# Will this change to a Trainium2 kernel pass its check?

The kernel runs 3 model parts in a row (bertl, olmo1, exaone) on the 8 cores of one Trainium2 chip. It is written with Tile and Bass and kept as a source tree under src/, which a build step joins into one file. The check builds it, runs it in the instruction-level simulator with the race detector on, and compares the outputs with a reference. The source before the change passes.

## The change

~~~diff
--- a/src/bertl/rows.py
+++ b/src/bertl/rows.py
@@ -15,9 +15,7 @@
     b, r = turn(plan.T_ROWS)
     k.pool.wait_ge(k.free[b], r + 1)
     k.pool.wait_ge(k.sem("r_o_n"), ARRIVED)
-    to_rank0(k, lambda rank: own(k, rank), k.t["y0_rows"][:], "r_y0")
-    k.act.wait_ge(k.free[b], r + 1)
-    k.act.dma_start(out=own(k, 0), in_=k.t["y0_rows"][:]).then_inc(k.sem("y0_own"), 16)
+    to_rank0(k, lambda rank: [(own(k, rank), k.t["y0_rows"][:])], "r_y0", "rows_sent")
 def own(k, rank):
     return k.dram["y0"].rearrange("(t s c) n -> s t c n", s=8, c=16)[rank]
 
--- a/src/common/arena.py
+++ b/src/common/arena.py
@@ -13,6 +13,7 @@
     "b_raw": (2656, [70, 128], BF),
     "scaled_bq": (2912, [128, 2], F32),
     "y0": (3072, [128, 8, 96], BF),
+    "rows_mine0": (6656, [128, 2, 512], BF),
     "prod": (3072, [64, 4, 8, 4], F32),
     "y0_rows": (4608, [96, 1024], BF),
     "trig": (6656, [128, 2, 512], BF),
@@ -85,6 +86,7 @@
     "sq2": (57344, [128, 2, 16, 32], BF),
     "hb": (59392, [128, 2, 16, 32], BF),
     "mix2": (48128, [128, 2, 512], BF),
+    "rows_mine1": (8192, [128, 2, 512], BF),
     "y1t": (51200, [128, 4, 16, 16], BF),
     "rows0": (53248, [128, 2048], BF),
     "rows1": (57344, [128, 2048], BF),
--- a/src/common/exchange.py
+++ b/src/common/exchange.py
@@ -4,16 +4,16 @@
 CREDIT = 16
 SENT = 16 * 4
 def route(logical):
-    rank = logical % CORES
-    return get_cc_xor_peer_info(logical, rank) if rank else None
-AT_RANK0 = sum(route(r).peer_dma_mask.bit_count() for r in range(1, CORES))
-def to_rank0(k, place, src, arrival):
+    return get_cc_xor_peer_info(logical, logical % CORES)
+AT_RANK0 = sum(route(r).peer_dma_mask.bit_count() for r in range(CORES))
+def to_rank0(k, parts, arrival, sent):
     for arm in k.pool.switch_core_id(n=128):
-        peer = route(arm.logical)
-        if peer:
-            k.pool.remote_dma(place(arm.logical % CORES), src, remote_sem=k.sem(arrival), local_sem=k.sem("rows_sent"), pid=peer.peer_pid,
-                              routing_id=peer.peer_routing_id, dma_engine_mask=peer.peer_dma_mask)
-            k.pool.sem_inc(k.sem(arrival), AT_RANK0)
+        rank, peer = arm.logical % CORES, route(arm.logical)
+        for out, src in parts(rank):
+            k.pool.remote_dma(out, src, remote_sem=k.sem(arrival), local_sem=k.sem(sent), pid=peer.peer_pid, routing_id=peer.peer_routing_id,
+                              dma_engine_mask=peer.peer_dma_mask)
+        if rank:
+            k.pool.sem_inc(k.sem(arrival), AT_RANK0 * len(parts(rank)))
 PAIR = 16
 def to_peer(k, out, src, arrival):
     for arm in k.pool.switch_core_id(n=128):
@@ -23,9 +23,7 @@
                           dma_engine_mask=peer.peer_dma_mask)
 def rows_sent(k, sends):
     for arm in k.pool.switch_core_id(n=128):
-        peer = route(arm.logical)
-        if peer:
-            k.pool.wait_ge(k.sem("rows_sent"), sends * peer.peer_dma_mask.bit_count())
+        k.pool.wait_ge(k.sem("rows_sent"), sends * route(arm.logical).peer_dma_mask.bit_count())
 def scatter(k, out, src, arrival, pattern, first=False, sent="sent"):
     return k.pool.remote_dma_broadcast_einops(out, src, remote_sem=k.sem(arrival), local_sem=k.sem(sent), rearrange=pattern,
                                               bir_kernel_barrier=GROUPS if first else None)
--- a/src/olmo1/reduce.py
+++ b/src/olmo1/reduce.py
@@ -15,22 +15,21 @@
     if t < 2:
         k.pool.wait_ge(*filled(k, work, base("red", t)))
         give_credit(k, f"r_o_credit{t}")
+def mine(k, t):
+    return k.t[f"rows_mine{t // 2}"][:, t % 2, :]
 def rows(k, t):
+    for_this = base("rows", t, ring=1)
+    b, r = turn(for_this)
     k.pe.wait_ge(*emptied(k, work, base("red", t)))
-    dst = k.t[f"rows{t}"][:16, :]
-    for z in range(2):
-        u = base("rows", t, ring=1) + z
-        b, r = turn(u)
-        k.pe.wait_ge(k.free[b], r)
-        for m in range(8):
-            last = k.pe.transpose(half_words(k, b)[:16, m * 128 : m * 128 + 128], k.t["y1t"][:, t, 8 * z + m, :], k.tab["ident"])
-        last.then_inc(k.ready[b])
-        engine = (k.act, k.dve)[z]
-        engine.wait_ge(*filled(k, turn, u))
-        out, src = dst[:, z * 1024 : z * 1024 + 1024], half_words(k, b)[:16, :]
-        copy = k.act.copy(out, src) if z == 0 else k.dve.tensor_copy(out, src)
-        copy.then_inc(k.free[b])
-        k.pool.wait_ge(*emptied(k, turn, u))
-    k.pool.sem_inc(k.sem(f"rows_own{t}"), 1)
-    to_rank0(k, lambda rank: k.t[f"rows{t}"][16 * rank : 16 * rank + 16, :], dst, f"r_y1_{t}")
+    k.pe.wait_ge(k.free[b], r)
+    for a in range(4):
+        for g in range(4):
+            out = half_words(k, b)[32 * g : 32 * g + 16, a * 128 : a * 128 + 128]
+            last = k.pe.transpose(out, k.t["y1t"][:, t, 4 * g + a, :], k.tab["ident"])
+    last.then_inc(k.ready[b])
+    k.dve.wait_ge(*filled(k, turn, for_this))
+    k.dve.tensor_copy(mine(k, t), half_words(k, b)[:, :512]).then_inc(k.free[b])
+    k.pool.wait_ge(*emptied(k, turn, for_this))
+    parts = [(slice(512 * g, 512 * g + 512), mine(k, t)[32 * g : 32 * g + 16, :]) for g in range(4)]
+    to_rank0(k, lambda rank: [(k.t[f"rows{t}"][16 * rank : 16 * rank + 16, c], src) for c, src in parts], f"r_y1_{t}", "rows_sent")
 
--- a/src/order.py
+++ b/src/order.py
@@ -20,7 +20,7 @@
 LAST += [("red", 2), ("rows", 2), ("fin",), ("fin_norm",), ("red", 3), ("rows", 3), ("fin_rows",)]
 ORDER = MIDDLE + LAST
 USES = {"scores": (1, 0, 0), "weigh": (0, 0, 0), "turned": (0, 1, 0), "mix": (0, 0, 1), "op": (1, 0, 0), "sum": (1, 0, 0), "mean": (0, 0, 1), "scale": (0, 0, 1)}
-USES |= {"keys": (0, 1, 0), "gate": (1, 0, 0), "up": (0, 0, 0), "down": (1, 0, 0), "red": (1, 0, 0), "rows": (0, 2, 0), "hand_over": (0, 0, 0)}
+USES |= {"keys": (0, 1, 0), "gate": (1, 0, 0), "up": (0, 0, 0), "down": (1, 0, 0), "red": (1, 0, 0), "rows": (0, 1, 0), "hand_over": (0, 0, 0)}
 USES |= {"project": (2, 0, 0), "head_norm": (1, 0, 0), "rotate": (1, 0, 0), "score": (1, 0, 2), "weights": (0, 1, 0), "mix3": (2, 0, 0), "mixed": (1, 0, 0)}
 USES |= {"o3": (1, 0, 0), "x31": (1, 0, 0), "x31_norm": (1, 0, 0), "gu3": (1, 0, 0), "d3": (1, 0, 0), "fin": (1, 0, 0), "fin_norm": (1, 0, 0), "fin_rows": (0, 2, 0)}
 BASE = {}
--- a/src/schedule.py
+++ b/src/schedule.py
@@ -55,10 +55,8 @@
                     nc.sync.dma_start(out=outs[2][:, :], in_=k.t["y2_rows"][:])
                 nc.sync.dma_start(out=outs[1][t * 128 : t * 128 + 128, :], in_=k.t[f"rows{t}"][:])
 def finished(k):
-    ends = {f"rows{t}": (k.sem(f"r_y1_{t}"), AT_RANK0) for t in range(4)} | {"y2_rows": (k.sem("y2_done"), 1)}
-    done = {(k.sem("r_y0"), AT_RANK0): [k.dram["y0"][:, :]], (k.sem("y0_own"), 16): [k.dram["y0"][:, :]], (k.sem("end"), 1): [k.psum[:]]}
-    for t in range(4):
-        done[k.sem(f"rows_own{t}"), 1] = [k.t[f"rows{t}"][:]]
+    ends = {f"rows{t}": (k.sem(f"r_y1_{t}"), 4 * AT_RANK0) for t in range(4)} | {"y2_rows": (k.sem("y2_done"), 1)}
+    done = {(k.sem("r_y0"), AT_RANK0): [k.dram["y0"][:, :]], (k.sem("end"), 1): [k.psum[:]]}
     kin = {n: arena.kin(k, n) for n in ends}
     for name, tensor in k.t.items():
         end = ends.get(name) or next((ends[n] for n in kin if name in kin[n]), (k.sem("end"), 1))
@@ -129,6 +127,6 @@
         k.pool.wait_ge(k.sem(f"o_mid_sent{t}"), 16)
         k.pool.wait_ge(k.sem(f"o_sent{t}"), 16)
     k.pool.wait_ge(k.sem("pair_sent"), 32)
-    rows_sent(k, 5)
+    rows_sent(k, 1 + 4 * 4)
     k.pool.sem_inc(k.sem("end"), 1)
 
~~~

## Review

The change reroutes the row exchange through remote_dma for every rank, adds two rows_mine tiles to the arena, and removes the rows_own and y0_own semaphores. How are the tiles in src/common/arena.py placed, and which entries overlap the offsets 6656 and 8192 where rows_mine0 and rows_mine1 are to lie?

~~~text
$ cat -n src/common/arena.py | sed -n '1,80p'
1	from src.common.kit import BF, F32
2	SLOTS, SLOT = 15, 8192
3	CONST, RING = 0, 11264
4	WORK = RING + SLOTS * SLOT
5	END = WORK + 78592
6	SIZE = {BF: 2, F32: 4}
7	CONSTANTS = {
8	    "tab": (0, [128, 560], BF),
9	    "ones_f": (1248, [128, 128], F32),
10	    "ones_h": (1760, [128, 2, 128], BF),
11	    "eps": (2272, [128, 2], F32),
12	    "b_vec": (2304, [128, 70], F32),
13	    "b_raw": (2656, [70, 128], BF),
14	    "scaled_bq": (2912, [128, 2], F32),
15	    "y0": (3072, [128, 8, 96], BF),
16	    "prod": (3072, [64, 4, 8, 4], F32),
17	    "y0_rows": (4608, [96, 1024], BF),
18	    "trig": (6656, [128, 2, 512], BF),
19	    "o_vec": (8704, [128, 32], F32),
20	    "e_vec": (8832, [128, 32], F32),
21	    "e_gain": (8960, [128, 2], F32),
22	    "turn": (8992, [128, 3, 128], F32),
23	    "mean64": (10528, [128, 128], F32),
24	    "hid3": (11040, [128, 4, 16], BF),
25	    "one_col": (11168, [128, 1], F32),
26	}
27	BERTL = {
28	    "tab_f": (53248, [128, 560], F32),
29	    "xb": (0, [128, 3, 1024], BF),
30	    "xo": (8704, [96, 1024], BF),
31	    "xt": (10752, [128, 8, 384], BF),
32	    "xot": (16896, [128, 8, 96], BF),
33	    "q": (18432, [128, 2, 384], BF),
34	    "k": (19968, [128, 2, 384], BF),
35	    "v": (21504, [128, 3, 256], BF),
36	    "p": (23040, [128, 4, 384], BF),
37	    "pt0": (26112, [128, 2, 3, 384], BF),
38	    "pt1": (53248, [128, 2, 3, 384], BF),
39	    "stat": (30720, [128, 3, 12], F32),
40	    "mix": (30880, [128, 8, 2, 3, 16], BF),
41	    "mixr": (32416, [128, 8, 96], BF),
42	    "x1": (33952, [128, 8, 96], F32),
43	    "sq": (37024, [128, 8, 96], BF),
44	    "rstd": (38560, [128, 2, 96], F32),
45	    "h1": (39328, [128, 8, 96], BF),
46	    "x1n": (40864, [128, 8, 96], F32),
47	    "hid": (43936, [128, 2, 16, 96], BF),
48	    "h1_peer": (10752, [128, 8, 96], BF),
49	    "y_peer": (12288, [128, 8, 96], BF),
50	    "y_part": (68608, [128, 8, 96], BF),
51	    "y": (50080, [128, 8, 96], F32),
52	}
53	OLMO1 = {
54	    "nt": (0, [128, 8, 8, 64], BF),
55	    "nord": (8192, [128, 8, 512], BF),
56	    "ab": (16384, [128, 2, 2, 512], BF),
57	    "diag_g": (18432, [128, 16, 128], BF),
58	    "q2": (20480, [128, 2, 512], BF),
59	    "k2": (22528, [128, 2, 512], BF),
60	    "v2": (24576, [128, 4, 256], BF),
61	    "p2": (26624, [128, 4, 512], BF),
62	    "pt2": (30720, [128, 2, 1280], BF),
63	    "n0": (53248, [128, 8, 64], F32),
64	    "n0_sq": (55296, [128, 8, 64], BF),
65	    "nb": (56320, [128, 8, 64], BF),
66	    "root2": (50176, [128, 2, 64], F32),
67	    "o_raw": (57856, [32, 128], BF),
68	    "trig_raw": (58112, [128, 2, 4, 2, 64], BF),
69	    "fsum": (60416, [128, 2, 96], F32),
70	    "stat2": (50688, [128, 3, 8], F32),
71	    "part_o0": (16384, [128, 2048], BF),
72	    "part_o1": (8192, [128, 2048], BF),
73	    "recv_o0": (39936, [128, 2048], BF),
74	    "recv_o1": (44032, [128, 2048], BF),
75	    "recv_o2": (61440, [128, 2048], BF),
76	    "recv_o3": (65536, [128, 2048], BF),
77	    "ht0": (0, [128, 8, 16, 32], BF),
78	    "ht1": (8192, [128, 8, 16, 32], BF),
79	    "hid2": (16384, [128, 8, 256], BF),
80	    "gate": (20480, [128, 2, 256], F32),
~~~

What stands in the rest of src/common/arena.py: the remaining offsets and the kin function that decides which tiles share an end?

~~~text
$ cat -n src/common/arena.py | sed -n '81,160p'
81	    "recv": (22528, [128, 2, 2048], BF),
82	    "part": (30720, [128, 2048], BF),
83	    "x2": (35840, [128, 16, 64], F32),
84	    "c2": (53248, [128, 2, 16, 32], F32),
85	    "sq2": (57344, [128, 2, 16, 32], BF),
86	    "hb": (59392, [128, 2, 16, 32], BF),
87	    "mix2": (48128, [128, 2, 512], BF),
88	    "y1t": (51200, [128, 4, 16, 16], BF),
89	    "rows0": (53248, [128, 2048], BF),
90	    "rows1": (57344, [128, 2048], BF),
91	    "rows2": (0, [128, 2048], BF),
92	    "rows3": (4096, [128, 2048], BF),
93	    "kt": (61440, [128, 8, 1024], BF),
94	    "ones_g": (77824, [128, 128], F32),
95	}
96	EXAONE = {
97	    "dup": (61440, [128, 2, 3, 128], F32),
98	    "cs_raw": (64512, [1, 2, 32], BF),
99	    "cs": (64640, [1, 2, 128], F32),
100	    "e_raw": (65664, [32, 128], BF),
101	    "gain_raw": (65920, [2, 2, 64], BF),
102	    "turn_sin": (66176, [128, 3, 128], F32),
103	    "x3e": (39936, [128, 8, 256], BF),
104	    "o3e": (44032, [128, 8, 256], BF),
105	    "qf": (48128, [128, 3, 16], F32),
106	    "qf_sq": (48320, [128, 48], F32),
107	    "root3": (48512, [128, 2, 48], F32),
108	    "qr": (48896, [128, 5, 16], BF),
109	    "qp": (49056, [128, 4, 2, 8, 4], BF),
110	    "stat3": (50688, [128, 8], F32),
111	    "vn": (51072, [16, 64], BF),
112	    "d3e": (61440, [128, 8, 256], BF),
113	    "p3": (65536, [128, 1024], BF),
114	    "pt3": (67584, [128, 8, 128], BF),
115	    "diag": (69632, [128, 4, 64], F32),
116	    "mix3": (72704, [128, 64], F32),
117	    "mix3e": (72960, [128, 4, 64], BF),
118	    "mt3": (73472, [128, 2, 16], BF),
119	    "sq3": (73536, [128, 16, 16], F32),
120	    "part3": (74560, [128, 16], F32),
121	    "t3": (74624, [128, 16, 16], F32),
122	    "x31": (75648, [128, 16, 16], F32),
123	    "x31b": (76672, [128, 16, 16], BF),
124	    "o3m": (77184, [128, 256], BF),
125	    "d3m": (65536, [128, 256], BF),
126	    "y2": (66048, [128, 16, 16], BF),
127	    "y2_rows": (68608, [16, 2048], BF),
128	    "gate3": (78336, [128, 4, 16], F32),
129	    "one_row": (67712, [1, 128], F32),
130	}
131	def kin(k, name):
132	    found, todo = {name}, [name]
133	    while todo:
134	        lo, hi = k.span[todo.pop()]
135	        todo += (new := {n for n, (a, b) in k.span.items() if a < hi and lo < b} - found)
136	        found |= new
137	    return found
138	def place(k):
139	    nc = k.nc
140	    base = (nc.sbuf_base + 31) // 32 * 32
141	    slab = nc.alloc_sbuf_tensor("slab", [128, END // 4], F32)
142	    areas = [(CONST, RING, CONSTANTS), (WORK, END, BERTL), (WORK, END, OLMO1), (WORK, END, EXAONE)]
143	    areas.append((RING, WORK, {f"slot{i}": (i * SLOT, [128, SLOT // 2], BF) for i in range(SLOTS)}))
144	    for start, end, plan in areas:
145	        for name, (at, shape, dtype) in plan.items():
146	            size = SIZE[dtype]
147	            for n in shape[1:]:
148	                size *= n
149	            assert start + at + size <= end, name
150	            k.span[name] = (start + at, start + at + size)
151	            k.t[name] = nc.alloc_sbuf_tensor_at(name, shape, dtype, offset=base + start + at)
~~~

The lines of src/common/arena.py show rows_mine0 on the bytes of trig in the constants area and rows_mine1 inside ht1, nord and part_o1 of the work area, beside rows3. The change edits finished in src/schedule.py. What modules, output DMAs and ends does the first part of that file set?

~~~text
$ cat -n src/schedule.py | sed -n '1,80p'
1	from concourse import mybir
2	from src.bertl import attention as b_attention
3	from src.bertl import ffn as b_ffn
4	from src.bertl import loads as b_loads
5	from src.bertl import norm_a as b_norm_a
6	from src.bertl import norm_m as b_norm_m
7	from src.bertl import oproj as b_oproj
8	from src.bertl import plan as b_plan
9	from src.bertl import qkv as b_qkv
10	from src.bertl import rows as b_rows
11	from src.bertl import turn_x as b_turn_x
12	from src.bertl.config import OWN, PEER, VEC_ROWS
13	from src.bertl.config import VECTORS as B_VECTORS
14	from src.bertl.config import tensors as b_tensors
15	from src.common import arena, banks, constants, stream
16	from src.common.exchange import ARRIVED, AT_RANK0, SENT, rows_sent
17	from src.common.kit import BF, CORES, Kit
18	from src.exaone import ffn as e_ffn
19	from src.exaone import final as e_final
20	from src.exaone import keys as e_keys
21	from src.exaone import loads as e_loads
22	from src.exaone import project_out as e_out
23	from src.exaone import query as e_query
24	from src.exaone import setup as e_setup
25	from src.exaone import softmax as e_softmax
26	from src.exaone import values as e_values
27	from src.olmo1 import attention as o_attention
28	from src.olmo1 import down as o_down
29	from src.olmo1 import fold as o_fold
30	from src.olmo1 import gate_up as o_gate_up
31	from src.olmo1 import handoff as o_handoff
32	from src.olmo1 import loads as o_loads
33	from src.olmo1 import norm_m as o_norm_m
34	from src.olmo1 import oproj as o_oproj
35	from src.olmo1 import plan as o_plan
36	from src.olmo1 import qkv as o_qkv
37	from src.olmo1 import reduce as o_reduce
38	from src.olmo1 import trig as o_trig
39	from src.olmo1.config import tensors as o_tensors
40	from src.order import ORDER
41	def run(tc, ins, outs):
42	    k = Kit(tc, ins, outs)
43	    nc = tc.nc
44	    arena.place(k)
45	    banks.place(k)
46	    pid = k.sp.partition_id()
47	    k.dram["y0"] = nc.dram_tensor("y0_rows_dram", [768, 1024], BF)
48	    with tc.tile_critical(name="layers", done=finished(k)):
49	        body(k, pid)
50	    for arm in tc.SwitchCoreId([mybir.EngineType.SP], n=128):
51	        if arm.logical % CORES == 0:
52	            nc.sync.dma_start(out=outs[0][:, :], in_=k.dram["y0"][:, :])
53	            for t in range(4):
54	                if t == 3:
55	                    nc.sync.dma_start(out=outs[2][:, :], in_=k.t["y2_rows"][:])
56	                nc.sync.dma_start(out=outs[1][t * 128 : t * 128 + 128, :], in_=k.t[f"rows{t}"][:])
57	def finished(k):
58	    ends = {f"rows{t}": (k.sem(f"r_y1_{t}"), AT_RANK0) for t in range(4)} | {"y2_rows": (k.sem("y2_done"), 1)}
59	    done = {(k.sem("r_y0"), AT_RANK0): [k.dram["y0"][:, :]], (k.sem("y0_own"), 16): [k.dram["y0"][:, :]], (k.sem("end"), 1): [k.psum[:]]}
60	    for t in range(4):
61	        done[k.sem(f"rows_own{t}"), 1] = [k.t[f"rows{t}"][:]]
62	    kin = {n: arena.kin(k, n) for n in ends}
63	    for name, tensor in k.t.items():
64	        end = ends.get(name) or next((ends[n] for n in kin if name in kin[n]), (k.sem("end"), 1))
65	        done.setdefault(end, []).append(tensor[:])
66	    return done
67	def body(k, pid):
68	    constants.fetch(k)
69	    constants.fetch_rows(k, k.act, k.t["b_raw"], [b_tensors(k)[n] for n in B_VECTORS], "b_vec_in")
70	    k.pool.wait_ge(k.sem("full1"), 32)
71	    constants.fetch_rows(k, k.pool, k.t["o_raw"], [o_tensors(k)[n] for n in ("g_a", "g_m")], "o_vec_in")
72	    o_loads.fetch_small(k)
73	    e_loads.fetch_small(k)
74	    loads = b_loads.weight_loads(k) + o_loads.weight_loads(k, e_loads.keys(k)) + e_loads.weight_loads(k)
75	    stream_loads(k, loads, pid)
76	    bertl(k)
77	    olmo1(k)
78	    for step in ORDER:
79	        STEPS[step[0]](k, *step[1:])
80	    end(k)
~~~

The arena lines give the overlaps of both new tiles. What list of steps does src/order.py hold, and how do USES and BASE count the ring uses of the rows step?

~~~text
$ cat -n src/order.py | sed -n '1,60p'
1	from src.olmo1 import plan
2	def attention():
3	    ops = [("op", t, n) for t in range(2) for n in range(4)]
4	    out = []
5	    for i in range(13):
6	        out += [("scores", i)] * (i < 8) + [("weigh", i - 1)] * (1 <= i < 9) + [("turned", i - 3)] * (3 <= i < 11)
7	        if i == 8:
8	            out += [("mix", 0, 0), ("mix", 0, 1)]
9	        out += ops[2 * (i - 9) : 2 * (i - 8)] if i > 8 else []
10	    return out + [("mix", 1, 0), ("mix", 1, 1)]
11	def ops(t):
12	    return [("op", t, n) for n in range(4)]
13	MIDDLE = attention() + ops(2) + ops(3) + [("sum", 0), ("sum", 1), ("mean", 0), ("scale", 0)]
14	MIDDLE += [("sum", 2), ("sum", 3), ("mean", 1), ("keys", 0), ("keys", 1), ("scale", 1), ("keys", 2), ("keys", 3)]
15	G = [[(z, 1, i) for z in ("gate", "up")] for i in range(8)]
16	D = [[("down", t, n) for n in range(4)] for t in range(4)]
17	LAST = [(z, 0, i) for i in range(8) for z in ("gate", "up")] + D[0] + D[1] + [("red", 0), ("hand_over",), *G[0], ("rows", 0), *G[1], G[2][0]]
18	LAST += [("project",), G[2][1], ("head_norm",), G[3][0], ("rotate",), G[3][1], ("score",), G[4][0], ("red", 1), G[4][1], ("weights",), ("rows", 1), ("mix3",)]
19	LAST += [*G[5], ("mixed",), ("o3",), *G[6], *G[7], D[2][0], ("x31",), D[2][1], ("x31_norm",), *D[2][2:], ("gu3",), D[3][0], ("d3",), *D[3][1:]]
20	LAST += [("red", 2), ("rows", 2), ("fin",), ("fin_norm",), ("red", 3), ("rows", 3), ("fin_rows",)]
21	ORDER = MIDDLE + LAST
22	USES = {"scores": (1, 0, 0), "weigh": (0, 0, 0), "turned": (0, 1, 0), "mix": (0, 0, 1), "op": (1, 0, 0), "sum": (1, 0, 0), "mean": (0, 0, 1), "scale": (0, 0, 1)}
23	USES |= {"keys": (0, 1, 0), "gate": (1, 0, 0), "up": (0, 0, 0), "down": (1, 0, 0), "red": (1, 0, 0), "rows": (0, 2, 0), "hand_over": (0, 0, 0)}
24	USES |= {"project": (2, 0, 0), "head_norm": (1, 0, 0), "rotate": (1, 0, 0), "score": (1, 0, 2), "weights": (0, 1, 0), "mix3": (2, 0, 0), "mixed": (1, 0, 0)}
25	USES |= {"o3": (1, 0, 0), "x31": (1, 0, 0), "x31_norm": (1, 0, 0), "gu3": (1, 0, 0), "d3": (1, 0, 0), "fin": (1, 0, 0), "fin_norm": (1, 0, 0), "fin_rows": (0, 2, 0)}
26	BASE = {}
27	_at = (plan.W_END, plan.T_END, plan.L_END)
28	for _step in ORDER:
29	    BASE[_step] = _at
30	    _at = tuple(x + y for x, y in zip(_at, USES[_step[0]]))
31	def base(*step, ring=0):
32	    return BASE[step][ring]
~~~

What do red and rows in src/olmo1/reduce.py do before the change, and which credits and waits guard rows0 to rows3?

~~~text
$ cat -n src/olmo1/reduce.py | sed -n '1,40p'
1	from src.common.banks import emptied, filled, half_words, turn, work
2	from src.common.exchange import ARRIVED, give_credit, to_rank0
3	from src.common.kit import ALU
4	from src.order import base
5	def run(k, t):
6	    b, r = work(base("red", t))
7	    k.pe.wait_ge(k.sem(f"r_o_part{t}"), ARRIVED)
8	    k.pe.wait_ge(k.free[b], r)
9	    for m in range(16):
10	        mm = k.pe.matmul(k.bank[b][:, m * 16 : m * 16 + 16], k.t["recv"][:, t % 2, m * 128 : m * 128 + 128], k.tab["sum16"], start=True, stop=True)
11	    mm.then_inc(k.ready[b])
12	    k.dve.wait_ge(k.ready[b], r + 1)
13	    ps = k.bank[b][:, :256].rearrange("p (m c) -> p m c", m=16)
14	    k.dve.tensor_tensor(k.t["y1t"][:, t], ps, k.t["x2"][:, :, t * 16 : t * 16 + 16], ALU.add).then_inc(k.free[b])
15	    if t < 2:
16	        k.pool.wait_ge(*filled(k, work, base("red", t)))
17	        give_credit(k, f"r_o_credit{t}")
18	def rows(k, t):
19	    k.pe.wait_ge(*emptied(k, work, base("red", t)))
20	    dst = k.t[f"rows{t}"][:16, :]
21	    for z in range(2):
22	        u = base("rows", t, ring=1) + z
23	        b, r = turn(u)
24	        k.pe.wait_ge(k.free[b], r)
25	        for m in range(8):
26	            last = k.pe.transpose(half_words(k, b)[:16, m * 128 : m * 128 + 128], k.t["y1t"][:, t, 8 * z + m, :], k.tab["ident"])
27	        last.then_inc(k.ready[b])
28	        engine = (k.act, k.dve)[z]
29	        engine.wait_ge(*filled(k, turn, u))
30	        out, src = dst[:, z * 1024 : z * 1024 + 1024], half_words(k, b)[:16, :]
31	        copy = k.act.copy(out, src) if z == 0 else k.dve.tensor_copy(out, src)
32	        copy.then_inc(k.free[b])
33	        k.pool.wait_ge(*emptied(k, turn, u))
34	    k.pool.sem_inc(k.sem(f"rows_own{t}"), 1)
35	    to_rank0(k, lambda rank: k.t[f"rows{t}"][16 * rank : 16 * rank + 16, :], dst, f"r_y1_{t}")
~~~

The order list places rows t after red t with three steps between for t of 0 and two for t of 1, and reduce.py imports the bank rings from src/common/banks.py. How many banks do turn and work cover, and what do half_words, filled and emptied return?

~~~text
$ cat -n src/common/banks.py | sed -n '1,50p'
1	from src.common.kit import BF, F32
2	WORK, TURN, HOLD = (0, 1, 2, 3), (4, 5), (6, 7)
3	def work(u):
4	    return WORK[u % 4], u // 4
5	def turn(u):
6	    return TURN[u % 2], u // 2
7	def hold(u):
8	    return HOLD[u % 2], u // 2
9	def place(k):
10	    k.psum = k.nc.alloc_psum_tensor("psum", [128, 4096], F32)
11	    k.bank = [k.psum[:, b * 512 : b * 512 + 512] for b in range(8)]
12	    k.ready = [k.sem(f"ready{b}") for b in range(8)]
13	    k.free = [k.sem(f"free{b}") for b in range(8)]
14	def half_words(k, b):
15	    return k.bank[b].bitcast(BF)
16	def keep_warm(k, b, n):
17	    for _ in range(n):
18	        k.pe.matmul(k.bank[b], k.tab["ident"], k.t["tab"][:, :512], start=True, stop=True)
19	def filled(k, ring, u):
20	    b, r = ring(u)
21	    return k.ready[b], r + 1
22	def emptied(k, ring, u):
23	    b, r = ring(u)
24	    return k.free[b], r + 1
~~~

The closing wait becomes 17 sends times the mask count, and rank 0 now sends to itself. Which lines of lib/concourse define get_cc_xor_peer_info and the peer masks?

~~~text
$ grep -rnE 'def get_cc_xor_peer_info|peer_dma_mask|def remote_dma\b|def remote_dma\(|dma_engine_mask' lib/concourse
(library or docs, not printed)
~~~

rows_mine0 lies on trig, and rows_mine1 on ht1, nord and part_o1. Which lines of src/ read or write these tiles by name, and which name ht, part_o, rows or y1t?

~~~text
$ grep -rnE '\"(trig|nord|ht0|ht1|xb|nt|y0_rows|o_vec|rows[0-9]|y1t)\"|f\"(ht|part_o|rows|r_o_credit|r_y1_)|\"ht|credit' src
src/olmo1/norm_m.py:20:    k.dve.tensor_tensor(c, c, over_tokens(k.t["o_vec"][:, GM : GM + 16], 32), ALU.mult).then_inc(k.sem("o_normed"))
src/olmo1/norm_m.py:26:    gather(k, k.t[f"ht{half}"][:].rearrange("p s m c -> p s (m c)"), k.t["hb"][:, half].rearrange("p m c -> p (m c)"), f"r_o_h{half}", "R p f -> S p R f")
src/olmo1/down.py:32:        k.pool.wait_ge(k.sem(f"r_o_credit{t - 2}"), CREDIT)
src/olmo1/trig.py:14:    k.dve.tensor_copy(k.t["trig"][:], out.rearrange("p (z c) -> p z c", z=2)).then_inc(k.free[b])
src/olmo1/reduce.py:2:from src.common.exchange import ARRIVED, give_credit, to_rank0
src/olmo1/reduce.py:14:    k.dve.tensor_tensor(k.t["y1t"][:, t], ps, k.t["x2"][:, :, t * 16 : t * 16 + 16], ALU.add).then_inc(k.free[b])
src/olmo1/reduce.py:17:        give_credit(k, f"r_o_credit{t}")
src/olmo1/reduce.py:20:    dst = k.t[f"rows{t}"][:16, :]
src/olmo1/reduce.py:26:            last = k.pe.transpose(half_words(k, b)[:16, m * 128 : m * 128 + 128], k.t["y1t"][:, t, 8 * z + m, :], k.tab["ident"])
src/olmo1/reduce.py:34:    k.pool.sem_inc(k.sem(f"rows_own{t}"), 1)
src/olmo1/reduce.py:35:    to_rank0(k, lambda rank: k.t[f"rows{t}"][16 * rank : 16 * rank + 16, :], dst, f"r_y1_{t}")
src/olmo1/handoff.py:21:    gather(k, k.t["nt"][:].rearrange("p s m c -> p s (m c)"), k.t["nb"][:].rearrange("p m c -> p (m c)"), "r_o_n", "R p f -> S p R f")
src/olmo1/fold.py:9:        k.dve.tensor_scalar(k.t["diag_g"][:, i, :], k.tab["ident"], k.t["o_vec"][:, GA + i : GA + i + 1], None, ALU.mult).then_inc(k.sem("o_diag"))
src/olmo1/qkv.py:11:    nat = k.t["nt"][:].rearrange("p s m (t c) -> p m t s c", t=4)
src/olmo1/qkv.py:41:        op = k.dve.tensor_tensor(k.t["ab"][:, i % 2, z, :], k.bank[b][:], k.t["trig"][:, z, :], ALU.mult)
src/olmo1/qkv.py:53:        k.dve.tensor_copy(k.t["nord"][:, m, :].rearrange("p (t s c) -> p t s c", t=4, s=8), nat[:, m]).then_inc(k.sem("o_nord"))
src/olmo1/qkv.py:58:        mm = k.pe.matmul(k.bank[b][:, :256], k.t["nord"][:, m, t * 128 : t * 128 + 128], w[:, m, :], start=m == 0, stop=m == 7)
src/olmo1/gate_up.py:14:    x = k.t[f"ht{half}"][:].rearrange("p s m (t c) -> p m t s c", t=2)
src/olmo1/oproj.py:22:    dst = k.t[f"part_o{t % 2}"][:, n * 512 : n * 512 + 512]
src/olmo1/oproj.py:30:    scatter(k, k.t[f"recv_o{t}"][:], k.t[f"part_o{t % 2}"][:], f"r_o_mid{t}", "R (S c) f -> S (R c) f", sent=f"o_mid_sent{t}")
src/bertl/rows.py:13:    k.dve.tensor_copy(k.t["y0_rows"][:], out[:96, :]).then_inc(k.free[b])
src/bertl/rows.py:18:    to_rank0(k, lambda rank: own(k, rank), k.t["y0_rows"][:], "r_y0")
src/bertl/rows.py:20:    k.act.dma_start(out=own(k, 0), in_=k.t["y0_rows"][:]).then_inc(k.sem("y0_own"), 16)
src/bertl/turn_x.py:12:            last = k.pe.transpose(out[:, m * 128 : m * 128 + 128], k.t["xb"][:, t, m::8], k.tab["ident"])
src/bertl/loads.py:24:        k.sp.dma_start(out=k.t["xb"][:, t, :], in_=x[bass.ds((pid // 4) * 384 + t * 128, 128), :]).then_inc(k.sem(f"b_x_in{t}"), 16)
src/schedule.py:56:                nc.sync.dma_start(out=outs[1][t * 128 : t * 128 + 128, :], in_=k.t[f"rows{t}"][:])
src/schedule.py:58:    ends = {f"rows{t}": (k.sem(f"r_y1_{t}"), AT_RANK0) for t in range(4)} | {"y2_rows": (k.sem("y2_done"), 1)}
src/schedule.py:61:        done[k.sem(f"rows_own{t}"), 1] = [k.t[f"rows{t}"][:]]
src/schedule.py:99:    constants.to_columns(k, k.t["o_raw"], k.t["o_vec"], 32, "o_vec_in", 32, o_plan.T_VEC)
src/schedule.py:127:    k.pool.wait_ge(k.sem("credits_out"), 32)
src/common/arena.py:17:    "y0_rows": (4608, [96, 1024], BF),
src/common/arena.py:18:    "trig": (6656, [128, 2, 512], BF),
src/common/arena.py:19:    "o_vec": (8704, [128, 32], F32),
src/common/arena.py:29:    "xb": (0, [128, 3, 1024], BF),
src/common/arena.py:54:    "nt": (0, [128, 8, 8, 64], BF),
src/common/arena.py:55:    "nord": (8192, [128, 8, 512], BF),
src/common/arena.py:77:    "ht0": (0, [128, 8, 16, 32], BF),
src/common/arena.py:78:    "ht1": (8192, [128, 8, 16, 32], BF),
src/common/arena.py:88:    "y1t": (51200, [128, 4, 16, 16], BF),
src/common/arena.py:89:    "rows0": (53248, [128, 2048], BF),
(46 lines in all)
~~~

The grep pointed to lib/concourse/replica_groups.py lines 536 and 551 for the peer record and its lookup. The tile accesses show trig read in qkv.py line 41 by the DVE. What does get_cc_xor_peer_info do for an exclusive-or of 0, where a core is its own peer?

~~~text
$ cat -n lib/concourse/replica_groups.py | sed -n '490,569p'
(library or docs, not printed)
~~~

Lines 551 to 565 of lib/concourse/replica_groups.py show that an exclusive-or of 0 passes the same physical core twice to the mask lookup, whose result those lines do not show. The copy now reads 128 PSUM partitions, of which the transposes fill 64. The ring lines of src/common/banks.py put turn on banks 4 and 5, so stale partitions there come from earlier turn uses. By order.py the keys step uses the turn ring before rows 0. In what format and over which partitions and bytes does src/exaone/keys.py fill its bank?

~~~text
$ cat -n src/exaone/keys.py | sed -n '1,50p'
1	from src.bertl import plan as first
2	from src.common.banks import half_words, turn
3	from src.common.stream import fetched, slot
4	from src.olmo1 import plan as before
5	from src.order import base
6	def early(k, j):
7	    transposes(k, j, first.T_KEYS + j - 4)
8	    if j == 4:
9	        k.act.wait_ge(k.sem("pair_sent"), 32)
10	    copy(k, j, first.T_KEYS + j - 4, k.act)
11	def run(k, j):
12	    transposes(k, j, base("keys", j, ring=1))
13	    copy(k, j, base("keys", j, ring=1), (k.act, k.dve)[j % 2])
14	def transposes(k, j, u):
15	    b, r = turn(u)
16	    s = slot(k, before.N_KEYS + j // 4).rearrange("p (b a d) -> p b a d", b=8, a=8)
17	    fetched(k, k.pe, before.N_KEYS + j // 4)
18	    k.pe.wait_ge(k.free[b], r)
19	    for half in range(2):
20	        for a in range(8):
21	            last = k.pe.transpose(half_words(k, b)[half * 64 : half * 64 + 64, a * 128 : a * 128 + 128], s[:, j % 4 * 2 + half, a, :], k.tab["ident"])
22	    last.then_inc(k.ready[b])
23	def copy(k, j, u, engine):
24	    b, r = turn(u)
25	    engine.wait_ge(k.ready[b], r + 1)
26	    done = k.act.copy(k.t["kt"][:, j, :], half_words(k, b)) if engine is k.act else k.dve.tensor_copy(k.t["kt"][:, j, :], half_words(k, b))
27	    done.then_inc(k.free[b])
~~~

The order list puts weights between rows 0 and rows 1 on the turn ring, so its bank is the one that rows 2 takes. In what format does src/exaone/softmax.py fill that bank?

~~~text
$ grep -rnE 'turn|half_words|transpose|bank\[|bitcast|def |copy' src/exaone/softmax.py
1:from src.common.banks import emptied, filled, half_words, hold, turn, work
6:def col(k, c):
7:    return k.t["stat3"][:, c : c + 1]
8:def score(k):
13:    k.pe.matmul(k.bank[b][:, :1], k.t["prod"][:].rearrange("p g b h -> p (g b h)"), k.t["one_col"][:64, :], start=True, stop=True).then_inc(k.ready[b])
20:                mm = k.pe.matmul(k.bank[b][32 * g : 32 * g + 32, :], q, k.t["kt"][:, 2 * g + jj, z * 512 : z * 512 + 512], start=jj == 0, stop=jj == 1)
29:    k.dve.tensor_scalar(col(k, BIAS), col(k, MAX), k.bank[new][:, :1], -SCALE, ALU.max, ALU.mult).then_inc(k.sem("e_soft"))
34:        k.act.activation(k.t["p3"][:, z * 512 : z * 512 + 512], k.bank[b], ACT.Exp, bias=col(k, BIAS), scale=SCALE, accum_out=col(k, SUM0 + z)).then_inc(k.free[b])
35:    k.act.activation(col(k, NEW), k.bank[new][:, :1], ACT.Exp, bias=col(k, BIAS), scale=SCALE).then_inc(k.free[new])
40:def weights(k):
41:    b, r = turn(base("weights", ring=1))
47:        last = k.pe.transpose(half_words(k, b)[:, a * 128 : a * 128 + 128], k.t["p3"][:, a * 128 : a * 128 + 128], k.tab["ident"])
50:    k.dve.tensor_copy(k.t["pt3"][:], half_words(k, b).rearrange("p (a c) -> p a c", a=8)).then_inc(k.free[b])
~~~

keys.py line 21 fills 128 partitions of its turn bank with half-word transposes and softmax.py line 47 does so for weights, so the stale halves are bf16. The own-core mask is not closed by a printed rule. The largest semaphore value stays unread too. Does the check accept the stale bf16 partitions, the new tiles and the own-core sends?

## Verdict

1. The change sends rank 0's rows by remote_dma too, stages y1 rows in rows_mine0 and rows_mine1, and drops rows_own, y0_own and one turn use per rows step.
2. rows_mine0 covers trig (6656 to 8704). trig is read at qkv.py line 41 on the DVE, which also writes rows_mine0 later, behind a wait on the ready count of PE, which had waited for those reads. y0_rows ends at 4608 + 2048 = 6656.
3. rows_mine1 (8192 to 10240) lies in ht1. Its gate_up reads precede rows 2 in order.py, and PE's ready count holds the DVE. rows3 ends at 4096 + 4096 = 8192.
4. Pool still waits on emptied before sending; each half of a rows_mine tile serves one t.
5. The copy reads 128 PSUM partitions, 64 of them stale. keys 0 to 3 filled both turn banks with bf16 over 128 partitions (keys.py line 21), weights likewise, so the stale words are likely finite, and they are not sent.
6. Counts: r_y1 expects 4 parts times AT_RANK0, now with rank 0; r_y0 expects one; rows_sent expects 1 + 4 * 4 sends. USES falls to 1, matching one ready and one free increment.
7. Landing in rows0 to rows3 keeps the chain r_o_part, PE, DVE, Pool.
8. Open: own-core mask and semaphore ceiling. The weightiest risk, stale PSUM, likely comes out harmless.

Forecast: passes.

## The check

~~~text
tile_stack_bertl_olmo1_exaone.py: 47 modules, 1807 lines
Relative error of output 0 in the simulator: 3.034e-03
Relative error of output 1 in the simulator: 5.762e-03
Relative error of output 2 in the simulator: 8.779e-03
1 passed
~~~

## What the pass rests on

The check passed, so stale halves, own-core sends and counts all held, without the pass saying why. Pool's wait on emptied between the DVE copy and the sends looks like the main support. Which other Pool instructions stand in src/olmo1 and src/exaone between red and rows, and could one of them cover the copy?

~~~text
$ grep -rnE 'k\.pool\.|gather\(|scatter\(|give_credit\(|to_rank0\(' src
src/olmo1/norm_m.py:24:    k.pool.wait_ge(k.sem("o_hb"), half + 1)
src/olmo1/norm_m.py:25:    k.pool.wait_ge(*((k.sem("o_mid_sent3"), 16) if half == 0 else (k.sem("r_o_h0"), ARRIVED)))
src/olmo1/norm_m.py:26:    gather(k, k.t[f"ht{half}"][:].rearrange("p s m c -> p s (m c)"), k.t["hb"][:, half].rearrange("p m c -> p (m c)"), f"r_o_h{half}", "R p f -> S p R f")
src/olmo1/down.py:28:        k.pool.wait_ge(*emptied(k, work, base("down", t, n)))
src/olmo1/down.py:30:        k.pool.wait_ge(k.sem("sent"), SENT)
src/olmo1/down.py:32:        k.pool.wait_ge(k.sem(f"r_o_credit{t - 2}"), CREDIT)
src/olmo1/down.py:33:    scatter(k, k.t["recv"][:, t % 2, :], k.t["part"][:], f"r_o_part{t}", "R (S c) f -> S (R c) f", sent=f"o_sent{t}")
src/olmo1/reduce.py:16:        k.pool.wait_ge(*filled(k, work, base("red", t)))
src/olmo1/reduce.py:17:        give_credit(k, f"r_o_credit{t}")
src/olmo1/reduce.py:32:    k.pool.wait_ge(*emptied(k, turn, for_this))
src/olmo1/reduce.py:34:    to_rank0(k, lambda rank: [(k.t[f"rows{t}"][16 * rank : 16 * rank + 16, c], src) for c, src in parts], f"r_y1_{t}", "rows_sent")
src/olmo1/handoff.py:20:    k.pool.wait_ge(k.sem("o_nb"), 1)
src/olmo1/handoff.py:21:    gather(k, k.t["nt"][:].rearrange("p s m c -> p s (m c)"), k.t["nb"][:].rearrange("p m c -> p (m c)"), "r_o_n", "R p f -> S p R f")
src/olmo1/loads.py:22:            k.pool.dma_start(out=k.t["trig_raw"][:, z, :, a, :], in_=w[n].rearrange("(t p) d -> p t d", p=128)).then_inc(k.sem("o_trig_in"), 16)
src/olmo1/oproj.py:29:        k.pool.wait_ge(*emptied(k, work, base("op", t, n)))
src/olmo1/oproj.py:30:    scatter(k, k.t[f"recv_o{t}"][:], k.t[f"part_o{t % 2}"][:], f"r_o_mid{t}", "R (S c) f -> S (R c) f", sent=f"o_mid_sent{t}")
src/bertl/norm_a.py:15:    k.pool.wait_ge(k.sem("b_normed"), 1)
src/bertl/norm_a.py:22:        k.pool.tensor_scalar(k.t["x1n"][:, m, :], x1[:, m, :], g, b, ALU.mult, ALU.add).then_inc(k.sem("b_x1n"))
src/bertl/rows.py:16:    k.pool.wait_ge(k.free[b], r + 1)
src/bertl/rows.py:17:    k.pool.wait_ge(k.sem("r_o_n"), ARRIVED)
src/bertl/rows.py:18:    to_rank0(k, lambda rank: [(own(k, rank), k.t["y0_rows"][:])], "r_y0", "rows_sent")
src/bertl/ffn.py:34:    k.pool.wait_ge(k.sem("b_h1"), 8)
src/bertl/ffn.py:63:        k.pool.wait_ge(k.free[b], r + 1)
src/bertl/oproj.py:11:        k.pool.wait_ge(k.free[b], r + 1)
src/bertl/oproj.py:12:    scatter(k, k.t["mixr"][:], k.t["mix"][:].rearrange("p s j t c -> p s (j t c)"), "r_b_mix", "R p S f -> S p R f", first=True)
src/schedule.py:68:    k.pool.wait_ge(k.sem("full1"), 32)
src/schedule.py:124:    k.pool.wait_ge(k.sem("sent"), SENT + 16 * 3)
src/schedule.py:125:    k.pool.wait_ge(k.sem("credits_out"), 32)
src/schedule.py:127:        k.pool.wait_ge(k.sem(f"o_mid_sent{t}"), 16)
src/schedule.py:128:        k.pool.wait_ge(k.sem(f"o_sent{t}"), 16)
src/schedule.py:129:    k.pool.wait_ge(k.sem("pair_sent"), 32)
src/schedule.py:131:    k.pool.sem_inc(k.sem("end"), 1)
src/common/exchange.py:9:def to_rank0(k, parts, arrival, sent):
src/common/exchange.py:10:    for arm in k.pool.switch_core_id(n=128):
src/common/exchange.py:13:            k.pool.remote_dma(out, src, remote_sem=k.sem(arrival), local_sem=k.sem(sent), pid=peer.peer_pid, routing_id=peer.peer_routing_id,
src/common/exchange.py:16:            k.pool.sem_inc(k.sem(arrival), AT_RANK0 * len(parts(rank)))
src/common/exchange.py:19:    for arm in k.pool.switch_core_id(n=128):
src/common/exchange.py:22:        k.pool.remote_dma(out, src, remote_sem=k.sem(arrival), local_sem=k.sem("pair_sent"), pid=peer.peer_pid, routing_id=peer.peer_routing_id,
src/common/exchange.py:25:    for arm in k.pool.switch_core_id(n=128):
src/common/exchange.py:26:        k.pool.wait_ge(k.sem("rows_sent"), sends * route(arm.logical).peer_dma_mask.bit_count())
(56 lines in all)
~~~

The order list puts hand_over and the first gate and up pair of half 1 between red 0 and rows 0. What does hand_over in src/exaone/query.py make Pool wait for, ahead of the y1 sends?

~~~text
$ cat -n src/exaone/query.py | sed -n '1,34p'
1	from src.common.banks import emptied, filled, work
2	from src.common.exchange import ARRIVED, gather
3	from src.common.norms import rsqrt
4	from src.common.kit import ACT, ALU, EXP_LN
5	from src.common.stream import fetched, rows_view, slot
6	from src.exaone import plan
7	from src.exaone.config import EPS
8	from src.order import base
9	def hand_over(k):
10	    k.pool.wait_ge(*emptied(k, work, base("red", 0)))
11	    gather(k, k.t["x3e"][:], k.t["y1t"][:, 0].rearrange("p m c -> p (m c)"), "r_e_x", "R p f -> S p R f")
12	def rows_in(k):
13	    return k.t["x3e"][:, 0].rearrange("p (m b) -> p m b", m=16)
14	def project(k):
15	    x, u = rows_in(k), base("project")
16	    wq, wkv = rows_view(slot(k, plan.N_Q), 16, 256), slot(k, plan.N_KV)[:, :2048].rearrange("p (z m n) -> p z m n", z=2, m=16)
17	    k.pe.wait_ge(k.sem("r_e_x"), ARRIVED)
18	    fetched(k, k.pe, plan.N_Q)
19	    fetched(k, k.pe, plan.N_KV)
20	    b, r = work(u)
21	    k.pe.wait_ge(k.free[b], r)
22	    for h in range(3):
23	        out = k.bank[b][:, h * 16 : h * 16 + 16] if h < 2 else k.bank[b][:64, 32:48]
24	        for m in range(16):
25	            w = wq[:, m, h * 128 : h * 128 + 128] if h < 2 else wkv[:, 0, m, :]
26	            mm = k.pe.matmul(out, w, x[:, m, :], start=m == 0, stop=m == 15)
27	    mm.then_inc(k.ready[b])
28	    b, r = work(u + 1)
29	    k.pe.wait_ge(k.free[b], r)
30	    for m in range(16):
31	        mm = k.pe.matmul(k.bank[b][:16, :64], x[:, m, :], wkv[:, 1, m, :], start=m == 0, stop=m == 15)
32	    mm.then_inc(k.ready[b])
33	    b, r = work(u)
34	    k.dve.memset(k.t["qp"][:, :, :, 4:, :], 0.0)
~~~

By order.py, gate and up of half 1 stand on PE and the DVE ahead of the transposes of rows 0. How much work and which waits does src/olmo1/gate_up.py place there, and is Pool among the engines?

~~~text
$ cat -n src/olmo1/gate_up.py | sed -n '1,36p'
1	from src.common.banks import emptied, work
2	from src.common.exchange import ARRIVED
3	from src.common.kit import ACT, ALU
4	from src.common.stream import fetched, rows_view, slot
5	from src.olmo1 import plan
6	from src.order import base
7	def gate(k, half, i):
8	    b, r = work(base("gate", half, i))
9	    k.pe.wait_ge(k.free[b], r)
10	    if i == 0:
11	        k.pe.wait_ge(k.sem(f"r_o_h{half}"), ARRIVED)
12	    project(k, half, i, 0, k.bank[b])
13	def project(k, half, i, z, ps):
14	    x = k.t[f"ht{half}"][:].rearrange("p s m (t c) -> p m t s c", t=2)
15	    n = plan.N_GU + i // 2 * 2 + z
16	    fetched(k, k.pe, n)
17	    w = rows_view(slot(k, n), 16, 256)
18	    for m in range(16):
19	        mm = k.pe.matmul(ps[:, z * 256 : z * 256 + 256], w[:, m, i % 2 * 128 : i % 2 * 128 + 128], x[:, m], start=m == 0, stop=m == 15)
20	    return mm
21	def up(k, half, i):
22	    b, r = work(base("gate", half, i))
23	    ps = k.bank[b]
24	    project(k, half, i, 1, ps).then_inc(k.ready[b])
25	    n = half * 8 + i
26	    k.act.wait_ge(k.ready[b], r + 1)
27	    if n >= 2:
28	        k.act.wait_ge(*emptied(k, work, base("gate", (n - 2) // 8, (n - 2) % 8)))
29	    k.act.activation(k.t["gate"][:, n % 2, :], ps[:, :256], ACT.Silu).then_inc(k.sem("o_gate"))
30	    if n == 0:
31	        k.dve.wait_ge(k.sem("o_mid_sent2"), 16)
32	    k.dve.wait_ge(k.sem("o_gate"), n + 1)
33	    k.dve.tensor_tensor(k.t["hid2"][:, i, :], k.t["gate"][:, n % 2, :], ps[:, 256:], ALU.mult).then_inc(k.free[b])
~~~

The wait stands near the end of the changed rows function. Which whole lines of the changed src/olmo1/reduce.py hold it, and does each occur once in the file?

~~~text
$ cat -n src/olmo1/reduce.py | sed -n '16,36p'
16	        k.pool.wait_ge(*filled(k, work, base("red", t)))
17	        give_credit(k, f"r_o_credit{t}")
18	def mine(k, t):
19	    return k.t[f"rows_mine{t // 2}"][:, t % 2, :]
20	def rows(k, t):
21	    for_this = base("rows", t, ring=1)
22	    b, r = turn(for_this)
23	    k.pe.wait_ge(*emptied(k, work, base("red", t)))
24	    k.pe.wait_ge(k.free[b], r)
25	    for a in range(4):
26	        for g in range(4):
27	            out = half_words(k, b)[32 * g : 32 * g + 16, a * 128 : a * 128 + 128]
28	            last = k.pe.transpose(out, k.t["y1t"][:, t, 4 * g + a, :], k.tab["ident"])
29	    last.then_inc(k.ready[b])
30	    k.dve.wait_ge(*filled(k, turn, for_this))
31	    k.dve.tensor_copy(mine(k, t), half_words(k, b)[:, :512]).then_inc(k.free[b])
32	    k.pool.wait_ge(*emptied(k, turn, for_this))
33	    parts = [(slice(512 * g, 512 * g + 512), mine(k, t)[32 * g : 32 * g + 16, :]) for g in range(4)]
34	    to_rank0(k, lambda rank: [(k.t[f"rows{t}"][16 * rank : 16 * rank + 16, c], src) for c, src in parts], f"r_y1_{t}", "rows_sent")
~~~

The Pool lines show hand_over waiting for red 0 alone (query.py line 10), so it does not cover the copy for rows 0; gate_up.py has no Pool wait, and line 32 of reduce.py occurs once. Without line 32, how does the check report the sends of rows_mine0?

Line 32 of src/olmo1/reduce.py makes Pool wait until the DVE copy into rows_mine has freed the turn bank. The remote_dma of line 34 reads those bytes. Without it Pool goes from the hand_over gather straight to the sends, while in program order 32 matmuls of gate and up (gate_up.py line 19) and 16 transposes stand on PE between red 0 and the copy. The transfer then likely reads rows_mine0 while its bytes were last written through trig, which lies on the same offset, so the read check should fire.

~~~diff
--- a/src/olmo1/reduce.py
+++ b/src/olmo1/reduce.py
@@ -29,7 +29,6 @@
     last.then_inc(k.ready[b])
     k.dve.wait_ge(*filled(k, turn, for_this))
     k.dve.tensor_copy(mine(k, t), half_words(k, b)[:, :512]).then_inc(k.free[b])
-    k.pool.wait_ge(*emptied(k, turn, for_this))
     parts = [(slice(512 * g, 512 * g + 512), mine(k, t)[32 * g : 32 * g + 16, :]) for g in range(4)]
     to_rank0(k, lambda rank: [(k.t[f"rows{t}"][16 * rank : 16 * rank + 16, c], src) for c, src in parts], f"r_y1_{t}", "rows_sent")
 
~~~

Bad read: the transfer of rows_mine0 at rows 0 likely finds bytes last written through trig, which should be reported as potentially conflicting, before the DVE copy lands; a data race report on rows_mine0 is the less likely outcome.

~~~text
tile_stack_bertl_olmo1_exaone.py: 47 modules, 1806 lines
E   concourse.bass_interp.WorkerFailure: Worker process crashed during simulation: 1 (exit code 1), 2 (exit code 1), 3 (exit code 1), 4 (exit code 1), 5 (exit code 1), 6 (exit code 1), 7 (exit code 1), 8 (exit code 1)
E   Worker 1 raised RuntimeError: Attempt to read data for sbuf tensor timed_kernel/rows_mine0_102 (id: 15) accessed memory that's potentially conflicting with
E     - timed_kernel/trig_105 (debug: Some(OpDebugInfo(OpDebugInfoData { op_name: None, tensorizer_id: None, filename: Some("tile_stack_bertl_olmo1_exaone.py"), lineno: Some(430), bass_funcname: Some("common_arena__place"), kernel_name: Some("test_tile_stack_bertl_olmo1_exaone:timed_kernel"), 
E    [len(self.mem_ids) = 139]
E   caused by RuntimeError: in instruction I-4039: OpDebugInfo(OpDebugInfoData { op_name: None, tensorizer_id: None, filename: Some("tile_stack_bertl_olmo1_exaone.py"), lineno: Some(63), bass_funcname: Some("common_exchange__to_rank0"), kernel_name: Some("test_tile_stack_bertl_olmo1_exaone:timed_kernel"), 
E   (The other workers' errors are in this exception's `raised`, and on stderr.)
1 failed
~~~

## Why

In src/olmo1/reduce.py the DVE copies the first 512 half-words of a turn bank into a rows_mine tile and increments that bank's free semaphore; Pool waits for that count on line 32 before to_rank0 issues the remote_dma that reads the tile. With this wait the changed kernel passed. With line 32 alone removed, worker 1 raised in to_rank0: its read of rows_mine0 was potentially conflicting with trig, which lies at the same offset, 6656. The runs bear out this wait; they do not isolate the stale PSUM partitions, rank 0's sends to itself, the new counts or the placement of rows_mine1.

In both passing versions Pool waited for the free counts of the copies that fill the y1 rows before sending them, and the changed version without that wait failed on the read of rows_mine0.

Read before the verdict: src/common/arena.py:1-80, src/common/arena.py:81-160, src/schedule.py:1-80, src/order.py:1-60, src/olmo1/reduce.py:1-40, src/common/banks.py:1-50, lib/concourse/replica_groups.py:490-569, src/exaone/keys.py:1-50.
